# Will this change to a Trainium2 kernel pass its check?

The kernel runs 4 model parts in a row (deberta, vae, musicgen, opt350) on the 8 cores of one Trainium2 chip. It is written with Tile and Bass and kept as a source tree under src/, which a build step joins into one file. The check builds it, runs it in the instruction-level simulator with the race detector on, and compares the outputs with a reference. The source before the change passes.

## The change

~~~diff
--- a/src/common/exchange.py
+++ b/src/common/exchange.py
@@ -1,42 +1,61 @@
+from dataclasses import dataclass
 from concourse import mybir
 from concourse.replica_groups import get_cc_xor_peer_info
 from src.common import order
 from src.common.kit import CORES
 GROUP = [list(range(CORES))]
 NODE = 128
-def gather(kit, dst, src, pattern):
-    _broadcast(kit, dst, src, repeat=pattern)
-def scatter(kit, dst, src, pattern):
-    _broadcast(kit, dst, src, rearrange=pattern)
-def gather_each(kit, parts):
-    with kit.tc.collective(replica_groups=GROUP, shared_outs=[d for d, _, _ in parts], sems=len(parts)) as cc:
+@dataclass
+class Land:
+    buf: str
+    copy: int = 0
+    shape: tuple = None
+    rows: int = 128
+class Post:
+    def __init__(self, kit, meetings):
+        self.kit, self.todo, self.now = kit, list(meetings), None
+        self.open()
+    def open(self):
+        if not self.todo or not self.todo[0][1]:
+            return
+        name, lands = self.todo.pop(0)
+        tiles = [self.kit.sb(l.buf, copy=l.copy, shape=l.shape) for l in lands]
+        aps = [t[0 : l.rows] for t, l in zip(tiles, lands)]
+        guard = self.kit.tc.collective(replica_groups=GROUP, shared_outs=aps, sems=len(aps))
+        self.now = name, tiles, aps, guard, guard.__enter__()
+    def gather(self, name, *parts):
+        return self._send(name, "repeat", parts)
+    def scatter(self, name, *parts):
+        return self._send(name, "rearrange", parts)
+    def _send(self, name, how, parts):
+        now, tiles, aps, guard, cc = self.now
+        assert now == name, (now, name)
         incs = [
-            cc.remote_dma_broadcast_einops(dst, src, remote_sem=sem, repeat=pattern) for sem, (dst, src, pattern) in zip(cc.sems, parts)
+            cc.remote_dma_broadcast_einops(dst, src, remote_sem=sem, **{how: pattern})
+            for sem, dst, (src, pattern) in zip(cc.sems, aps, parts)
         ]
-        for sem, inc, (dst, _, _) in zip(cc.sems, incs, parts):
+        for sem, inc, dst in zip(cc.sems, incs, aps):
             cc.wait_inc(sem, inc, acquire=[dst])
-def _broadcast(kit, dst, src, **how):
-    with kit.tc.collective(replica_groups=GROUP, shared_outs=[dst], sems=1) as cc:
-        (sem,) = cc.sems
-        inc = cc.remote_dma_broadcast_einops(dst, src, remote_sem=sem, **how)
-        cc.wait_inc(sem, inc, acquire=[dst])
-def to_root(kit, land, sends, stream, gate):
-    with kit.tc.collective(replica_groups=GROUP, shared_outs=land, sems=1, stream=stream) as cc:
-        (sem,) = cc.sems
-        for arm in kit.tc.SwitchCoreId([mybir.EngineType.Pool], n=NODE):
-            rank = arm.logical % CORES
-            if rank:
-                to = get_cc_xor_peer_info(arm.logical, rank)
-                for dst, src in sends(rank):
-                    dma = cc.remote_dma(
-                        dst, src, remote_sem=sem, pid=to.peer_pid, routing_id=to.peer_routing_id, dma_engine_mask=to.peer_dma_mask
-                    )
-                    order.after(kit, dma, gate, "send to rank 0 late")
-            else:
-                cc.wait_entry_barrier(synchronizes=[])
-                peers = range(1, CORES)
-                engines = [get_cc_xor_peer_info(arm.logical ^ r, r).peer_dma_mask.bit_count() for r in peers]
-                cc.wait_inc(sem, sum(e * len(sends(r)) for e, r in zip(engines, peers)), acquire=land)
+        guard.__exit__(None, None, None)
+        self.open()
+        return tiles
+    def to_root(self, name, land, sends, gate):
+        assert self.todo.pop(0) == (name, ())
+        with self.kit.tc.collective(replica_groups=GROUP, shared_outs=land, sems=1, stream=name) as cc:
+            (sem,) = cc.sems
+            for arm in self.kit.tc.SwitchCoreId([mybir.EngineType.Pool], n=NODE):
+                rank = arm.logical % CORES
+                if rank:
+                    to = get_cc_xor_peer_info(arm.logical, rank)
+                    route = dict(pid=to.peer_pid, routing_id=to.peer_routing_id, dma_engine_mask=to.peer_dma_mask)
+                    for dst, src in sends(rank):
+                        order.after(self.kit, cc.remote_dma(dst, src, remote_sem=sem, **route), gate, "send to rank 0 late")
+                else:
+                    cc.wait_entry_barrier(synchronizes=[])
+                    peers = range(1, CORES)
+                    engines = [get_cc_xor_peer_info(arm.logical ^ r, r).peer_dma_mask.bit_count() for r in peers]
+                    cc.wait_inc(sem, sum(e * len(sends(r)) for e, r in zip(engines, peers)), acquire=land)
+        self.open()
 def at_root(kit, stores, gate):
     for arm in kit.tc.SwitchCoreId([mybir.EngineType.SP], n=NODE):
         if arm.logical % CORES == 0:
--- a/src/common/groupnorm.py
+++ b/src/common/groupnorm.py
@@ -1,8 +1,7 @@
-from src.common import exchange
 from src.common.kit import ALU, AX, CORES, P
 def stats(kit, stat, t, x):
     kit.nc.vector.bn_stats(stat[:, t, 0:6], x)
-def send(kit, stat, shift, half, ends, ex, everyone, also=()):
+def send(kit, name, stat, shift, half, ends, ex, also=()):
     nc = kit.nc
     tiles = stat.shape[1]
     pairs = stat.rearrange("p t (e v) -> p t e v", v=3)
@@ -15,7 +14,7 @@
     nc.vector.tensor_add(ex[:, :, 0:2], stat[:, :, 1:3], stat[:, :, 4:6])
     for i, e in enumerate(ends or ()):
         nc.gpsimd.tensor_copy(ex[:, :, 2 + i : 3 + i], e)
-    exchange.gather_each(kit, [(everyone[:], ex, "R p t v -> S p R t v"), *also])
+    return kit.post.gather(name, (ex, "R p t v -> S p R t v"), *also)
 def affine(kit, everyone, scratch, group, gain, bias, eps, mhalf, bank, meanwhile):
     nc = kit.nc
     tiles = everyone.shape[2]
--- a/src/deberta/attention.py
+++ b/src/deberta/attention.py
@@ -1,4 +1,3 @@
-from src.common import exchange
 from src.common.events import Events
 from src.common.kit import ACT, ALU, BF16, F32
 from src.deberta import biases
@@ -130,6 +129,5 @@
     with kit.tc.tile_critical(name="d_attention", done=done):
         p.run()
         p.ev.close(done, p.tiles())
-    recv = kit.state["d_recv"] = kit.sb("d_recv")
-    exchange.scatter(kit, recv[:], p.send[:], "R p S t c -> S p R t c")
+    (kit.state["d_recv"],) = kit.post.scatter("d_mix", (p.send[:], "R p S t c -> S p R t c"))
 
--- a/src/deberta/output.py
+++ b/src/deberta/output.py
@@ -22,7 +22,7 @@
     y, small = kit.state["d_yn"], kit.state["d_ys"]
     land, tiny = kit.sb("d_land"), kit.sb("d_tiny")
     kit.state.update(d_land=land, d_tiny=tiny)
-    exchange.to_root(kit, [land[:], tiny[:]], lambda r: [(land[:, r, :], y[:]), (tiny[16 * r : 16 * r + 16], small[0:16])], "y0", gate)
+    kit.post.to_root("y0", [land[:], tiny[:]], lambda r: [(land[:, r, :], y[:]), (tiny[16 * r : 16 * r + 16], small[0:16])], gate)
 def store(kit, gate):
     out = kit.outs[0]
     y, small, land, tiny = (kit.state[n] for n in ("d_yn", "d_ys", "d_land", "d_tiny"))
--- a/src/deberta/plan.py
+++ b/src/deberta/plan.py
@@ -28,7 +28,7 @@
         Buf("d_PT", (KB, 128), BF16, "d_attn", "d_attn", copies=4),
         Buf("d_st", (4,), F32, "d_attn", "d_attn", copies=4),
         Buf("d_send", (8, 2, 80), BF16, "d_attn", "d_mix"),
-        Buf("d_recv", (8, 2, 80), BF16, "d_attn", "d_mix"),
+        Buf("d_recv", (8, 2, 80), BF16, "d_load", "d_mix"),
         Buf("d_wo", (4, 2, D), BF16, "d_load", "d_mix"),
         Buf("d_up", (KT, FF), BF16, "d_load", "d_ffn"),
         Buf("d_down", (FT, D), BF16, "d_load", "d_ffn"),
--- a/src/musicgen/attention.py
+++ b/src/musicgen/attention.py
@@ -1,4 +1,4 @@
-from src.common import exchange, norms, warm
+from src.common import norms, warm
 from src.common.kit import ACT, ALU, AX, BF16
 from src.common.matmul import accumulate
 from src.musicgen.config import EPS, KT
@@ -57,9 +57,9 @@
     o = kit.bank(3, [128, 128], name="o")
     for h in range(2):
         nc.tensor.matmul(o[64 * h : 64 * h + 64, :], v[:, 64 * h : 64 * h + 64], PT[:, h, :], start=True, stop=True)
-    mixT, mixes = kit.sb("m_mixT", copy=i), kit.sb("m_mixes", copy=i)
+    mixT = kit.sb("m_mixT", copy=i)
     nc.vector.tensor_copy(mixT[:], o[:])
-    exchange.gather(kit, mixes[:], mixT[:], "R p c -> S p R c")
+    (mixes,) = kit.post.gather(f"m_mix{i}", (mixT[:], "R p c -> S p R c"))
     meanwhile()
     warm.up(kit, 6, 8)
     return mixes
--- a/src/musicgen/ffn.py
+++ b/src/musicgen/ffn.py
@@ -1,4 +1,4 @@
-from src.common import exchange, norms, warm
+from src.common import norms, warm
 from src.common.kit import ACT, ALU
 from src.common.matmul import accumulate
 from src.musicgen.attention import norm_T
@@ -13,21 +13,21 @@
         accumulate(nc, ps[:, f, :], ((st["m_up"][:, k, 128 * f : 128 * f + 128], hT[:, k, :]) for k in range(KT)))
     nc.scalar.activation(hid[:], ps[:], ACT.Gelu_apprx_tanh)
     norms.table(kit)
-    part, parts = kit.sb("m_part"), kit.sb("m_parts")
+    part = kit.sb("m_part")
     for half in range(2):
         ps = kit.bank(4 + half, [128, 512], name="down")
         cols = slice(512 * half, 512 * half + 512)
         accumulate(nc, ps[:], ((hid[:, k, :], st["m_down"][:, k, cols]) for k in range(FT)))
         out = part[:, 4 * half : 4 * half + 4, :].rearrange("p a b -> p (a b)")
         nc.vector.scalar_tensor_tensor(out, x[:, cols], 0.125, ps[:], ALU.mult, ALU.add)
-    exchange.scatter(kit, parts[:], part[:], "R p S c -> S p R c")
+    (parts,) = kit.post.scatter("m_part", (part[:], "R p S c -> S p R c"))
     warm.up(kit, 6, 10)
     ps = kit.bank(7, [128, 128], name="sum")
     accumulate(nc, ps[:], ((kit.ident[:], parts[:, r, :]) for r in range(8)))
     total = kit.sb("m_sum")
     nc.vector.tensor_copy(total[:], ps[:])
-    y2 = st["m_y2"] = kit.sb("m_y2")
-    exchange.gather(kit, y2[:], total[:], "R p c -> S p R c")
+    (y2,) = kit.post.gather("m_sum", (total[:], "R p c -> S p R c"))
+    st["m_y2"] = y2
     warm.up(kit, 6, 12)
     nc.sync.dma_start(out=kit.outs[2][:, :], in_=y2[:].rearrange("p a b -> p (a b)"))
 
--- a/src/musicgen/layer.py
+++ b/src/musicgen/layer.py
@@ -1,8 +1,6 @@
-from src.common import exchange
 from src.musicgen import attention, ffn
 def hand_over(kit, meanwhile):
-    odd = kit.state["m_odd"] = kit.sb("m_odd")
-    exchange.gather(kit, odd[0:64], kit.state["v_y1"][1::2, :], "R p c -> S p R c")
+    (kit.state["m_odd"],) = kit.post.gather("m_odd", (kit.state["v_y1"][1::2, :], "R p c -> S p R c"))
     meanwhile()
 def run(kit, fills):
     attention.run(kit, fills)
--- a/src/musicgen/plan.py
+++ b/src/musicgen/plan.py
@@ -17,7 +17,7 @@
         Buf("m_memT", (MT, 128), BF16, "v_c1", "m_self"),
         Buf("m_shift", (128,), BF16, "d_load", "m_self"),
         Buf("m_mask", (128,), BF16, "d_load", "m_self"),
-        Buf("m_odd", (8, 512), BF16, "v_out", "m_self"),
+        Buf("m_odd", (8, 512), BF16, "v_qkv", "m_self"),
         Buf("m_x", (D,), F32, "m_self", "m_ffn", copies=2),
         Buf("m_n", (D,), BF16, "m_self", "m_ffn"),
         Buf("m_hT", (KT, 128), BF16, "m_self", "m_ffn"),
@@ -31,10 +31,10 @@
         Buf("m_P", (2, 128), BF16, "m_self", "m_cross"),
         Buf("m_PT", (2, 128), BF16, "m_self", "m_cross"),
         Buf("m_mixT", (128,), BF16, "m_self", "m_cross", copies=2),
-        Buf("m_mixes", (8, 128), BF16, "m_self", "m_cross", copies=2),
+        Buf("m_mixes", (8, 128), BF16, "v_out", "m_cross", copies=2),
         Buf("m_hid", (FT, 128), BF16, "m_ffn", "m_ffn"),
         Buf("m_part", (8, 128), BF16, "m_ffn", "m_ffn"),
-        Buf("m_parts", (8, 128), BF16, "m_ffn", "m_ffn"),
+        Buf("m_parts", (8, 128), BF16, "m_cross", "m_ffn"),
         Buf("m_sum", (128,), BF16, "m_ffn", "m_ffn"),
         Buf("m_y2", (8, 128), BF16, "m_ffn", "o_qkv"),
     ]
--- a/src/opt350/attention.py
+++ b/src/opt350/attention.py
@@ -1,4 +1,4 @@
-from src.common import exchange, norms, softmax, warm
+from src.common import norms, softmax, warm
 from src.common.kit import ALU, BF16, F32
 from src.common.matmul import accumulate
 from src.opt350.config import B, EPS, KT, PAST
@@ -52,11 +52,11 @@
     two = PT[:].rearrange("p (h b) -> p b h", h=2)
     for b in range(B):
         nc.tensor.matmul(o[:, b, :], st["o_V"][:, b, :], two[:, b, :], start=False, stop=b == B - 1)
-    mixT, mixes = kit.sb("o_mixT"), kit.sb("o_mixes")
+    mixT = kit.sb("o_mixT")
     for h in range(2):
         r = slice(64 * h, 64 * h + 64)
         nc.vector.tensor_copy(mixT[r, :], o[r, :, h])
-    exchange.gather(kit, mixes[:], mixT[:], "R p c -> S p R c")
+    (mixes,) = kit.post.gather("o_mix", (mixT[:], "R p c -> S p R c"))
     warm.up(kit, 1, 7)
     return mixes
 def layer_norm(kit, i, v, out, gain, bias):
--- a/src/opt350/ffn.py
+++ b/src/opt350/ffn.py
@@ -1,4 +1,4 @@
-from src.common import exchange, warm
+from src.common import warm
 from src.common.kit import BF16
 from src.common.matmul import accumulate
 from src.opt350.attention import layer_norm
@@ -16,9 +16,9 @@
     ps = kit.bank(2, [128, KT, B], name="down")
     for f in range(KT):
         accumulate(nc, ps[:, f, :], ((st["o_down"][:, k, 128 * f : 128 * f + 128], hid[:, k, :]) for k in range(FT)))
-    part, parts = kit.sb("o_part"), kit.sb("o_parts")
+    part = kit.sb("o_part")
     nc.vector.tensor_copy(part[:], ps[:])
-    exchange.gather(kit, parts[:], part[:], "R p k c -> S p R k c")
+    (parts,) = kit.post.gather("o_part", (part[:], "R p k c -> S p R k c"))
     warm.up(kit, 4, 10)
     v = kit.sb("o_v", copy=1)
     base = kit.sb("o_v", copy=0)
--- a/src/opt350/plan.py
+++ b/src/opt350/plan.py
@@ -25,7 +25,7 @@
         Buf("o_st", (4,), F32, "o_attn", "o_attn"),
         Buf("o_pn", (1,), F32, "o_attn", "o_attn"),
         Buf("o_mixT", (B,), BF16, "o_attn", "o_attn"),
-        Buf("o_mixes", (8, B), BF16, "o_attn", "o_attn"),
+        Buf("o_mixes", (8, B), BF16, "m_ffn", "o_attn"),
         Buf("o_v", cols, F32, "o_attn", "end", copies=2),
         Buf("o_vb", cols, BF16, "o_attn", "end", copies=2),
         Buf("o_ln", (2, B), F32, "o_attn", "end", copies=2),
--- a/src/schedule.py
+++ b/src/schedule.py
@@ -1,4 +1,5 @@
 from src.common import arena, consts, norms, order, stream
+from src.common.exchange import Land, Post
 from src.deberta import config as d_config, layer as d_layer, load as d_load, output as d_output, plan as d_plan
 from src.musicgen import config as m_config, layer as m_layer, load as m_load, plan as m_plan
 from src.opt350 import attention as o_attention, config as o_config, ffn as o_ffn, load as o_load, plan as o_plan
@@ -6,6 +7,20 @@
 STAGES = [
     "d_load", "d_qkv", "d_attn", "d_mix", "d_ffn", "d_out", "v_c1", "v_c2", "v_qkv", "v_attn", "v_out",
     "m_self", "m_cross", "m_ffn", "o_qkv", "o_attn", "end",
+]
+MEETINGS = [
+    ("d_mix", [Land("d_recv")]),
+    *((f"v_gn{i}", [Land("v_all", i, (8, 4, 4))]) for i in (0, 1)),
+    ("v_gn2", [Land("v_all", 2, (8, 4, 2)), Land("v_xs")]),
+    ("y0", ()),
+    ("m_odd", [Land("m_odd", rows=64)]),
+    ("m_mix0", [Land("m_mixes", 0)]),
+    ("y1", ()),
+    ("m_mix1", [Land("m_mixes", 1)]),
+    ("m_part", [Land("m_parts")]),
+    ("m_sum", [Land("m_y2")]),
+    ("o_mix", [Land("o_mixes")]),
+    ("o_part", [Land("o_parts")]),
 ]
 def shard_spec():
     return {**d_config.SHARDS, **v_config.SHARDS, **m_config.SHARDS, **o_config.SHARDS}
@@ -22,6 +37,7 @@
         d_layer.start(kit)
         constants(kit)
         with order.by_hand(kit):
+            kit.post = Post(kit, MEETINGS)
             d_layer.run(kit, lambda k: v_conv.take(kit, k))
             v_plan.VECS.turn(kit, 7)
             v_layer.run(kit, lambda: while_second_norm(kit))
--- a/src/vae/attention.py
+++ b/src/vae/attention.py
@@ -33,8 +33,8 @@
         moved(kit, ps, f, out, scale(f), shift(f))
 def queries(kit):
     nc, st = kit.nc, kit.state
-    xs = st["v_xs"] = kit.sb("v_xs")
-    a, b, _ = conv.norm(kit, 2, st["v_stat"][:], None, None, "g_at", "b_at", also=[(xs[:], st["v_x2b"][:], "R p t c -> S p R t c")])
+    also = [(st["v_x2b"][:], "R p t c -> S p R t c")]
+    a, b, _, (st["v_xs"],) = conv.norm(kit, 2, st["v_stat"][:], None, None, "g_at", "b_at", also=also)
     h, qT, q2, sq = kit.sb("v_h"), kit.sb("v_qT"), kit.sb("v_q2"), st["v_bias"][:, 1, :]
     affine(kit, h, st["v_x2"], a, b)
     square(kit, st["v_wq"], h, qT, lambda f: SCALE, lambda f: sq[:, f : f + 1])
--- a/src/vae/conv.py
+++ b/src/vae/conv.py
@@ -7,9 +7,8 @@
 def norm(kit, i, stat, shift, ends, gain, bias, also=(), fill=lambda: None):
     nc, mask = kit.nc, kit.state["v_mask"]
     width = 4 if ends is not None else 2
-    ex, everyone = kit.sb("v_ex", copy=i, shape=(KT, width)), kit.sb("v_all", copy=i, shape=(8, KT, width))
-    scratch = kit.sb("v_gn", copy=i)
-    groupnorm.send(kit, stat, shift, HALF, ends, ex[:], everyone, also)
+    ex, scratch = kit.sb("v_ex", copy=i, shape=(KT, width)), kit.sb("v_gn", copy=i)
+    everyone, *landed = groupnorm.send(kit, f"v_gn{i}", stat, shift, HALF, ends, ex[:], also)
     fill()
     col = scratch[:, 128:136]
     def pick():
@@ -27,7 +26,7 @@
         kit.state["v_mhalf"][:], 7, pick,
     )
     kit.mark(f"v_gn{i}", first)
-    return a, b, col.rearrange("p (s t) -> p s t", s=2)
+    return a, b, col.rearrange("p (s t) -> p s t", s=2), landed
 def halo(kit, wide, a, b, col):
     nc, mask = kit.nc, kit.state["v_mask"]
     nc.vector.tensor_mul(col, col, a.unsqueeze(1).to_broadcast([128, 2, KT]))
@@ -58,7 +57,7 @@
 def run(kit, fills):
     nc, yT, shift = kit.nc, kit.state["d_yT"], kit.sb("v_bias")
     ends = (yT[:, 0:KT, 0:1], yT[:, 0:KT, 143:144])
-    a, b, col = norm(kit, 0, kit.state["v_stat"][:], None, ends, "g_r1", "b_r1", fill=fills[0])
+    a, b, col, _ = norm(kit, 0, kit.state["v_stat"][:], None, ends, "g_r1", "b_r1", fill=fills[0])
     nc.vector.tensor_add(shift[:, 0, :], VECS.span(kit, "b_c1c", KT), VECS.span(kit, "time", KT))
     wide = kit.sb("v_wide", copy=0)
     for t in range(KT):
@@ -70,7 +69,7 @@
         groupnorm.stats(kit, stat, t, out[t][:])
         nc.scalar.activation(ends[:, :, t], out[t][:, 0:128:127], ACT.Identity, bias=shift[:, 0, t : t + 1])
     ends = (ends[:, 0, :].unsqueeze(2), ends[:, 1, :].unsqueeze(2))
-    a, b, col = norm(kit, 1, stat[:], shift[:, 0, :], ends, "g_r2", "b_r2", fill=fills[1])
+    a, b, col, _ = norm(kit, 1, stat[:], shift[:, 0, :], ends, "g_r2", "b_r2", fill=fills[1])
     wide = kit.sb("v_wide", copy=1)
     moved = shift[:, 2, :]
     nc.vector.tensor_mul(moved, shift[:, 0, :], a)
--- a/src/vae/layer.py
+++ b/src/vae/layer.py
@@ -7,7 +7,7 @@
 def send(kit, gate):
     y1, land = kit.state["v_y1"], kit.sb("v_land")
     kit.state["v_land"] = land
-    exchange.to_root(kit, [land[:]], lambda r: [(land[:, r, :], y1[:])], "y1", gate)
+    kit.post.to_root("y1", [land[:]], lambda r: [(land[:, r, :], y1[:])], gate)
 def store(kit, gate):
     out, y1, land = kit.outs[1], kit.state["v_y1"], kit.state["v_land"]
     exchange.at_root(kit, [(out[0:128, :], y1[:]), (out[128:1024, :].rearrange("(r p) c -> p r c", p=128), land[:, 1:8, :])], gate)
--- a/src/vae/plan.py
+++ b/src/vae/plan.py
@@ -19,7 +19,7 @@
         Buf("v_mhalf", (KT,), F32, "d_load", "v_qkv"),
         Buf("v_zero", (1,), F32, "d_load", "v_qkv"),
         Buf("v_ex", (KT, 4), F32, "v_c1", "v_qkv", copies=3),
-        Buf("v_all", (8, KT, 4), F32, "v_c1", "v_qkv", copies=3),
+        Buf("v_all", (8, KT, 4), F32, "d_mix", "v_qkv", copies=3),
         Buf("v_gn", (136,), F32, "v_c1", "v_out", copies=3),
         Buf("v_stat", (KT, 6), F32, "d_out", "v_qkv", copies=3),
         Buf("v_ends", (2, KT), F32, "v_c1", "v_c2"),
@@ -31,7 +31,7 @@
         Buf("v_qT", (KT, 128), BF16, "v_qkv", "v_attn"),
         Buf("v_q2", (KT, 128), BF16, "v_qkv", "v_attn"),
         Buf("v_x2b", (KT, 128), BF16, "v_c2", "v_attn"),
-        Buf("v_xs", (8, KT, 128), BF16, "v_c2", "v_attn"),
+        Buf("v_xs", (8, KT, 128), BF16, "v_c1", "v_attn"),
         Buf("v_xn", (8, C), BF16, "v_attn", "v_attn"),
         Buf("v_wkT", sq, BF16, "v_c1", "v_qkv"),
         Buf("v_P", (POS,), BF16, "v_attn", "v_attn"),
~~~

## Review

The diff opens the collectives of gathers and scatters in Post, apart from their sends, and adds a MEETINGS list after the stage list of src/schedule.py, and a Post in its run. In what order does the whole of src/schedule.py run the layers, and where does it place the sends to rank 0 against the gathers?

~~~text
$ cat -n src/schedule.py | sed -n '1,80p'
1	from src.common import arena, consts, norms, order, stream
2	from src.deberta import config as d_config, layer as d_layer, load as d_load, output as d_output, plan as d_plan
3	from src.musicgen import config as m_config, layer as m_layer, load as m_load, plan as m_plan
4	from src.opt350 import attention as o_attention, config as o_config, ffn as o_ffn, load as o_load, plan as o_plan
5	from src.vae import config as v_config, conv as v_conv, layer as v_layer, load as v_load, plan as v_plan
6	STAGES = [
7	    "d_load", "d_qkv", "d_attn", "d_mix", "d_ffn", "d_out", "v_c1", "v_c2", "v_qkv", "v_attn", "v_out",
8	    "m_self", "m_cross", "m_ffn", "o_qkv", "o_attn", "end",
9	]
10	def shard_spec():
11	    return {**d_config.SHARDS, **v_config.SHARDS, **m_config.SHARDS, **o_config.SHARDS}
12	def run(kit):
13	    bufs = consts.bufs(STAGES[0], STAGES[-1]) + d_plan.bufs() + v_plan.bufs() + m_plan.bufs() + o_plan.bufs()
14	    table = arena.plan(bufs, STAGES)
15	    sb_pool, ps_pool = arena.pools(kit.tc)
16	    with sb_pool as sb, ps_pool as ps:
17	        kit.arena = arena.Arena(kit.tc, sb, ps, table)
18	        consts.build(kit)
19	        norms.table(kit)
20	        loads = d_load.LOADS + v_load.EARLY + o_load.EARLY + v_load.LOADS + m_load.LOADS + o_load.VECTORS + o_load.FIRST + m_load.LATE + o_load.LATE
21	        kit.stream = stream.Stream(kit, loads)
22	        d_layer.start(kit)
23	        constants(kit)
24	        with order.by_hand(kit):
25	            d_layer.run(kit, lambda k: v_conv.take(kit, k))
26	            v_plan.VECS.turn(kit, 7)
27	            v_layer.run(kit, lambda: while_second_norm(kit))
28	            d_output.send(kit, kit.marks["v_s"])
29	            m_layer.hand_over(kit, lambda: m_load.memory(kit))
30	            fills = [while_self_gathers, after_self, while_cross_gathers, after_cross]
31	            m_layer.run(kit, [lambda f=f: f(kit) for f in fills])
32	            o_attention.take_rows(kit)
33	            d_output.store(kit, kit.marks["o_in"])
34	            o_attention.run(kit)
35	            v_layer.store(kit, kit.marks["o_mix"])
36	            o_ffn.run(kit)
37	def constants(kit):
38	    v_load.constants(kit)
39	    m_load.constants(kit)
40	    o_load.constants(kit)
41	def while_second_norm(kit):
42	    d_output.rows(kit)
43	    m_plan.VECS.turn(kit, 5)
44	def while_self_gathers(kit):
45	    kit.stream.issue("o_wo", gate=kit.marks["m_in"])
46	    o_load.turn_keys(kit)
47	def after_self(kit):
48	    kit.stream.issue("m_wco", gate=kit.marks["m_mix0"])
49	    v_layer.send(kit, kit.marks["m_mix0"])
50	def while_cross_gathers(kit):
51	    o_plan.VECS.turn(kit, 0)
52	def after_cross(kit):
53	    kit.stream.issue("o_down", gate=kit.marks["m_mix1"])
~~~

src/schedule.py lines 25 to 36 run the four layers in turn; the send for y0 is line 28 and that for y1 is line 49, inside the musicgen fills. Buffer ranges in the plan hunks are names of stages passed to arena.plan at line 14. How does src/common/arena.py place buffers, and what does it check when one is taken?

~~~text
$ cat -n src/common/arena.py | sed -n '1,75p'
1	from dataclasses import dataclass
2	from concourse import mybir
3	import concourse.bass as bass
4	from src.common.kit import F32, P
5	LIMIT = 207 * 1024
6	ALIGN = 64
7	@dataclass
8	class Buf:
9	    name: str
10	    shape: tuple
11	    dtype: object
12	    first: str
13	    last: str
14	    copies: int = 1
15	    offset: int = -1
16	    def bytes(self):
17	        n = mybir.dt.size(self.dtype)
18	        for d in self.shape:
19	            n *= d
20	        return -(-n // ALIGN) * ALIGN
21	def _first_fit(bufs, at):
22	    placed, offsets = [], {}
23	    for b in bufs:
24	        lo, hi, need = at[b.first], at[b.last], b.bytes() * b.copies
25	        assert lo <= hi, b.name
26	        busy = sorted((offsets[o.name], offsets[o.name] + o.bytes() * o.copies) for o in placed if at[o.first] <= hi and at[o.last] >= lo)
27	        off = 0
28	        for s, e in busy:
29	            if off + need <= s:
30	                break
31	            off = max(off, e)
32	        offsets[b.name] = off
33	        placed.append(b)
34	    return max(offsets[b.name] + b.bytes() * b.copies for b in bufs), offsets
35	def plan(bufs, stages):
36	    at = {s: i for i, s in enumerate(stages)}
37	    size, span = (lambda b: b.bytes() * b.copies), (lambda b: at[b.last] - at[b.first])
38	    keys = [lambda b: (-size(b), at[b.first]), lambda b: (-span(b), -size(b)), lambda b: -size(b) * (1 + span(b)), lambda b: (at[b.first], -size(b))]
39	    top, offsets = min((_first_fit(sorted(bufs, key=k), at) for k in keys), key=lambda r: r[0])
40	    assert top <= LIMIT, f"SBUF plan needs {top} bytes of {LIMIT}"
41	    for b in bufs:
42	        b.offset = offsets[b.name]
43	    return {b.name: b for b in bufs}
44	class Arena:
45	    def __init__(self, tc, sb_pool, ps_pool, table):
46	        self.tc, self.sb_pool, self.ps_pool, self.table = tc, sb_pool, ps_pool, table
47	        self.count = 0
48	    def sb(self, name, copy=0, shape=None, dtype=None):
49	        b = self.table[name]
50	        assert copy < b.copies
51	        self.count += 1
52	        return self.sb_pool.tile(
53	            [P, *(shape or b.shape)], dtype or b.dtype, name=f"{name}_{self.count}", offset=b.offset + copy * b.bytes()
54	        )
55	    def bank(self, first, shape, dtype=F32, name="ps"):
56	        self.count += 1
57	        return self.ps_pool.tile(list(shape), dtype, name=f"{name}_{self.count}", offset=first * 2048)
58	def pools(tc):
59	    return (
60	        tc.tile_pool(name="sb", bufs=1),
61	        tc.tile_pool(name="ps", bufs=1, space=bass.MemoryType.PSUM),
62	    )
~~~

arena.py lines 21 to 34 let two buffers share bytes only when their stage ranges are disjoint; line 53 takes a fixed offset, and the shown lines add no check of use. The diff calls kit.tc.collective in Post.open, before the send. Where in lib/concourse is collective defined, with its entry barrier and wait_inc?

~~~text
$ grep -rnE 'def collective|entry_barrier|class .*Collective|def wait_inc|def remote_dma|shared_outs|exit_barrier' lib/concourse
(library or docs, not printed)
~~~

The grep pointed to lib/concourse/tile.py line 603 for TileCollectiveContext, with wait_inc at 727 and the entry wait called at 938 and 949. What contract does that class state for entering early?

~~~text
$ cat -n lib/concourse/tile.py | sed -n '603,682p'
(library or docs, not printed)
~~~

Where do the stage ranges of the opt350 and musicgen buffers lie, as lifetimes ending at v_qkv, v_out, m_ffn or o_attn decide who shares bytes with the early landing tiles?

~~~text
$ grep -rnE 'Buf\("[mo]_|Buf\("v_(land|y|x|w|at)' src
src/opt350/plan.py:10:        *(Buf("o_w" + n, (KT, 128), BF16, "v_attn", "o_qkv") for n in ("q", "k", "v")),
src/opt350/plan.py:11:        Buf("o_wo", (KT, D), BF16, "v_attn", "o_attn"),
src/opt350/plan.py:12:        Buf("o_up", (KT, FF), BF16, "v_attn", "end"),
src/opt350/plan.py:13:        Buf("o_down", (FT, D), BF16, "v_attn", "end"),
src/opt350/plan.py:14:        Buf("o_bv", (128,), BF16, "v_attn", "o_qkv"),
src/opt350/plan.py:15:        Buf("o_K", (B, 128), BF16, "d_attn", "m_cross"),
src/opt350/plan.py:16:        Buf("o_V", (B, 128), BF16, "d_attn", "o_attn"),
src/opt350/plan.py:17:        Buf("o_KT", (B, 129), BF16, "m_self", "o_attn"),
src/opt350/plan.py:18:        Buf("o_Q", (B, 64), BF16, "d_load", "o_attn"),
src/opt350/plan.py:19:        Buf("o_vs", (128,), BF16, "d_load", "o_attn"),
src/opt350/plan.py:20:        Buf("o_diag", (B, 2), BF16, "d_load", "o_attn"),
src/opt350/plan.py:21:        Buf("o_new", (B, 2), BF16, "o_attn", "o_attn"),
src/opt350/plan.py:22:        Buf("o_xT", cols, BF16, "o_qkv", "end"),
src/opt350/plan.py:23:        Buf("o_P", (129,), BF16, "o_attn", "o_attn"),
src/opt350/plan.py:24:        Buf("o_PT", (64,), BF16, "o_attn", "o_attn"),
src/opt350/plan.py:25:        Buf("o_st", (4,), F32, "o_attn", "o_attn"),
src/opt350/plan.py:26:        Buf("o_pn", (1,), F32, "o_attn", "o_attn"),
src/opt350/plan.py:27:        Buf("o_mixT", (B,), BF16, "o_attn", "o_attn"),
src/opt350/plan.py:28:        Buf("o_mixes", (8, B), BF16, "o_attn", "o_attn"),
src/opt350/plan.py:29:        Buf("o_v", cols, F32, "o_attn", "end", copies=2),
src/opt350/plan.py:30:        Buf("o_vb", cols, BF16, "o_attn", "end", copies=2),
src/opt350/plan.py:31:        Buf("o_ln", (2, B), F32, "o_attn", "end", copies=2),
src/opt350/plan.py:32:        Buf("o_x1", cols, BF16, "o_attn", "end"),
src/opt350/plan.py:33:        Buf("o_hf", (FT, B), F32, "o_attn", "end"),
src/opt350/plan.py:34:        Buf("o_hid", (FT, B), BF16, "o_attn", "end"),
src/opt350/plan.py:35:        Buf("o_part", cols, BF16, "o_attn", "end"),
src/opt350/plan.py:36:        Buf("o_parts", (8, *cols), BF16, "o_attn", "end"),
src/opt350/plan.py:37:        Buf("o_y3T", cols, BF16, "end", "end"),
src/opt350/plan.py:38:        Buf("o_y3", (D,), BF16, "end", "end"),
src/musicgen/plan.py:8:        *(Buf("m_w" + n, (KT, 128), BF16, "d_ffn", "m_self") for n in ("q", "k", "v")),
src/musicgen/plan.py:9:        Buf("m_wo", (KT, D), BF16, "d_ffn", "m_self"),
src/musicgen/plan.py:10:        Buf("m_wcq", (KT, 128), BF16, "d_ffn", "m_cross"),
src/musicgen/plan.py:11:        Buf("m_wck", (MT, 128), BF16, "d_ffn", "m_cross"),
src/musicgen/plan.py:12:        Buf("m_wcv", (MT, 128), BF16, "d_ffn", "m_cross"),
src/musicgen/plan.py:13:        Buf("m_wco", (KT, D), BF16, "v_c1", "m_cross"),
src/musicgen/plan.py:14:        Buf("m_up", (KT, 512), BF16, "d_ffn", "m_ffn"),
src/musicgen/plan.py:15:        Buf("m_down", (FT, D), BF16, "d_ffn", "m_ffn"),
src/musicgen/plan.py:16:        Buf("m_mem", (MEM,), BF16, "d_ffn", "m_self"),
src/musicgen/plan.py:17:        Buf("m_memT", (MT, 128), BF16, "v_c1", "m_self"),
src/musicgen/plan.py:18:        Buf("m_shift", (128,), BF16, "d_load", "m_self"),
(74 lines in all)
~~~

The opt350 ranges of plan.py lines 10 to 38 were shown, the vae and deberta ranges were not. Which ranges do the vae buffers have, against v_all from d_mix and v_xs from v_c1?

~~~text
$ grep -rnE 'Buf\("[vd]_|Buf\("d|Buf\(.*for|"v_c[12]"|"d_out"|^    *(sq|cols|wide).*=' src/vae/plan.py
8:    sq = (KT, C)
10:        Buf("v_c1", (3, *sq), BF16, "d_attn", "v_c1"),
11:        Buf("v_c2", (3, *sq), BF16, "d_attn", "v_c2"),
12:        Buf("v_wq", sq, BF16, "d_ffn", "v_qkv"),
13:        Buf("v_wk", sq, BF16, "d_ffn", "v_qkv"),
14:        Buf("v_wv", sq, BF16, "d_ffn", "v_out"),
15:        Buf("v_wo", sq, BF16, "d_ffn", "v_out"),
16:        Buf("v_bo", (C,), BF16, "d_ffn", "v_out"),
17:        Buf("v_mask", (18,), F32, "d_load", "v_c2"),
18:        Buf("v_group", (128,), F32, "d_load", "v_qkv"),
19:        Buf("v_mhalf", (KT,), F32, "d_load", "v_qkv"),
20:        Buf("v_zero", (1,), F32, "d_load", "v_qkv"),
21:        Buf("v_ex", (KT, 4), F32, "v_c1", "v_qkv", copies=3),
22:        Buf("v_all", (8, KT, 4), F32, "v_c1", "v_qkv", copies=3),
23:        Buf("v_gn", (136,), F32, "v_c1", "v_out", copies=3),
24:        Buf("v_stat", (KT, 6), F32, "d_out", "v_qkv", copies=3),
25:        Buf("v_ends", (2, KT), F32, "v_c1", "v_c2"),
26:        Buf("v_wide", (KT, 130), BF16, "v_c1", "v_c2", copies=2),
27:        Buf("v_x2", (KT, 128), F32, "v_c2", "v_out"),
28:        Buf("v_x2n", (C,), F32, "v_c2", "v_out"),
29:        Buf("v_h", (KT, 128), BF16, "v_qkv", "v_qkv"),
30:        Buf("v_bias", (4, KT), F32, "v_c1", "v_qkv"),
31:        Buf("v_qT", (KT, 128), BF16, "v_qkv", "v_attn"),
32:        Buf("v_q2", (KT, 128), BF16, "v_qkv", "v_attn"),
33:        Buf("v_x2b", (KT, 128), BF16, "v_c2", "v_attn"),
34:        Buf("v_xs", (8, KT, 128), BF16, "v_c2", "v_attn"),
35:        Buf("v_xn", (8, C), BF16, "v_attn", "v_attn"),
36:        Buf("v_wkT", sq, BF16, "v_c1", "v_qkv"),
37:        Buf("v_P", (POS,), BF16, "v_attn", "v_attn"),
38:        Buf("v_PT", (8, 128), BF16, "v_attn", "v_attn"),
39:        Buf("v_st", (4,), F32, "v_attn", "v_attn"),
40:        Buf("v_mixT", (KT, 128), BF16, "v_attn", "v_out", copies=2),
41:        Buf("v_y1", (C,), BF16, "v_out", "end"),
42:        Buf("v_land", (8, C), BF16, "v_out", "end"),
~~~

In src/deberta/plan.py, also in the diff, which buffers end before v_c1, as src/schedule.py line 42 runs d_output.rows during the second norm?

~~~text
$ cat -n src/deberta/plan.py | sed -n '1,60p'
1	from src.common.arena import Buf
2	from src.common.kit import BF16, F32
3	from src.common.vectors import Pack, whole
4	from src.deberta.config import COLS, D, FF, FT, H, KB, KT, S, T_COLS
5	VECS = Pack("d_vecs", "d_load", "d_out", [
6	    whole("o", "deberta_b_o", KT), whole("g_a", "deberta_g_a", KT), whole("b_a", "deberta_b_a", KT),
7	    whole("up", "deberta_b_up", FT), whole("down", "deberta_b_down", KT), whole("g_m", "deberta_g_m", KT), whole("b_m", "deberta_b_m", KT),
8	])
9	def bufs():
10	    return VECS.bufs() + [
11	        Buf("d_heads", (64,), BF16, "d_load", "d_qkv"),
12	        Buf("d_early", (7,), F32, "d_load", "d_attn"),
13	        Buf("d_xn", (D,), BF16, "d_load", "d_qkv", copies=KB),
14	        Buf("d_xT", (KT, S), BF16, "d_load", "d_qkv"),
15	        Buf("d_wq", (KT, 192), BF16, "d_load", "d_qkv"),
16	        Buf("d_wk", (KT, 192), BF16, "d_load", "d_qkv"),
17	        Buf("d_w2", (KT, 128), BF16, "d_load", "d_qkv", copies=2),
18	        Buf("d_QT2", (640,), BF16, "d_qkv", "d_attn"),
19	        Buf("d_wv", (KT, 192), BF16, "d_load", "d_qkv"),
20	        Buf("d_T", (H, T_COLS), BF16, "d_load", "d_attn"),
21	        Buf("d_xo", (2, D), BF16, "d_load", "d_attn"),
22	        Buf("d_xoT", (KT, COLS), BF16, "d_load", "d_mix"),
23	        Buf("d_QT", (2, 640), BF16, "d_qkv", "d_attn"),
24	        Buf("d_KT", (2, S), BF16, "d_qkv", "d_attn"),
25	        Buf("d_V", (KB, 192), BF16, "d_qkv", "d_attn"),
26	        Buf("d_P", (S,), BF16, "d_attn", "d_attn", copies=3),
27	        Buf("d_neg", (S,), F32, "d_attn", "d_attn", copies=2),
28	        Buf("d_PT", (KB, 128), BF16, "d_attn", "d_attn", copies=4),
29	        Buf("d_st", (4,), F32, "d_attn", "d_attn", copies=4),
30	        Buf("d_send", (8, 2, 80), BF16, "d_attn", "d_mix"),
31	        Buf("d_recv", (8, 2, 80), BF16, "d_attn", "d_mix"),
32	        Buf("d_wo", (4, 2, D), BF16, "d_load", "d_mix"),
33	        Buf("d_up", (KT, FF), BF16, "d_load", "d_ffn"),
34	        Buf("d_down", (FT, D), BF16, "d_load", "d_ffn"),
35	        Buf("d_v", (KT, COLS), F32, "d_mix", "d_out"),
36	        Buf("d_vb", (KT, COLS), BF16, "d_mix", "d_out"),
37	        Buf("d_sq", (KT, COLS), BF16, "d_mix", "d_out"),
38	        Buf("d_mean", (COLS,), F32, "d_mix", "d_out"),
39	        Buf("d_rstd", (COLS,), F32, "d_mix", "d_out"),
40	        Buf("d_x1", (COLS,), BF16, "d_mix", "d_out", copies=KT),
41	        Buf("d_hid", (FT, COLS), BF16, "d_ffn", "d_ffn"),
42	        Buf("d_yT", (KT, COLS), BF16, "d_ffn", "m_self"),
43	        Buf("d_yn", (D,), BF16, "v_c1", "end"),
44	        Buf("d_ys", (2, D), BF16, "v_c1", "end"),
45	        Buf("d_land", (8, D), BF16, "v_c1", "end"),
46	        Buf("d_tiny", (2, D), BF16, "v_c1", "end"),
47	    ]
~~~

The hunk at src/deberta/output.py holds the sends of y0. Which tiles does its function rows read or write after the second norm has been sent and v_xs would be taken?

~~~text
$ cat -n src/deberta/output.py | sed -n '1,35p'
1	from src.common import exchange
2	from src.common.kit import BF16
3	from src.deberta.config import KT
4	def rows(kit):
5	    nc, yT = kit.nc, kit.state["d_yT"]
6	    cols = yT[:].rearrange("p k (hf c) -> p k hf c", hf=2)
7	    y, small = kit.sb("d_yn"), kit.sb("d_ys")
8	    for half in range(2):
9	        at = slice(384 * half, 384 * half + 384)
10	        ps = kit.bank(5, [128, 3, 128], BF16, "yT")
11	        for j in range(3):
12	            for hf in range(2):
13	                nc.tensor.transpose(ps[64 * hf : 64 * hf + 64, j, :], cols[:, 3 * half + j, hf, 0:64], kit.ident[:])
14	        nc.vector.tensor_copy(y[:, at], ps[:].rearrange("p a b -> p (a b)"))
15	        ps = kit.bank(6, [128, 2, 3, 128], BF16, "ysT")
16	        for j in range(3):
17	            for hf in range(2):
18	                nc.tensor.transpose(ps[0:16, hf, j, :], cols[:, 3 * half + j, hf, 64:80], kit.ident[:])
19	        nc.scalar.copy(small[0:16, :, at], ps[0:16].rearrange("p h a b -> p h (a b)"))
20	    kit.state.update(d_yn=y, d_ys=small)
21	def send(kit, gate):
22	    y, small = kit.state["d_yn"], kit.state["d_ys"]
23	    land, tiny = kit.sb("d_land"), kit.sb("d_tiny")
24	    kit.state.update(d_land=land, d_tiny=tiny)
25	    exchange.to_root(kit, [land[:], tiny[:]], lambda r: [(land[:, r, :], y[:]), (tiny[16 * r : 16 * r + 16], small[0:16])], "y0", gate)
26	def store(kit, gate):
27	    out = kit.outs[0]
28	    y, small, land, tiny = (kit.state[n] for n in ("d_yn", "d_ys", "d_land", "d_tiny"))
29	    lines = out[0:256, :].rearrange("(b hf q) c -> b q hf c", b=2, hf=2)
30	    exchange.at_root(kit, [
31	        (out[256:384, :], y[:]),
32	        (out[384:1280, :].rearrange("(r p) c -> p r c", p=128), land[:, 1:8, :]),
33	        (lines[0, 0:16], small[0:16]),
34	        (lines[0, 16:64], tiny[16:64]),
35	        (lines[1], tiny[64:128]),
~~~

The function rows uses d_yT, ending m_self, and d_yn and d_ys, ending end; these overlap v_xs in stage, so the arena separates them. Next, MEETINGS puts y1 between m_mix0 and m_mix1 while src/schedule.py line 49 sends it in a fill. Where does src/musicgen/attention.py, named in the diff, call each fill against its two gathers?

~~~text
$ cat -n src/musicgen/attention.py | sed -n '50,110p'
50	    for h in range(2):
51	        nc.vector.tensor_scalar_mul(prob[:, h, :], prob[:, h, :], st[:, 4 + h : 5 + h])
52	    ps = kit.bank(2, [128, 2, 128], BF16, "pT")
53	    for h in range(2):
54	        nc.tensor.transpose(ps[:, h, :], prob[:, h, :], kit.ident[:])
55	    PT = kit.sb("m_PT")
56	    nc.vector.tensor_copy(PT[:], ps[:])
57	    o = kit.bank(3, [128, 128], name="o")
58	    for h in range(2):
59	        nc.tensor.matmul(o[64 * h : 64 * h + 64, :], v[:, 64 * h : 64 * h + 64], PT[:, h, :], start=True, stop=True)
60	    mixT, mixes = kit.sb("m_mixT", copy=i), kit.sb("m_mixes", copy=i)
61	    nc.vector.tensor_copy(mixT[:], o[:])
62	    exchange.gather(kit, mixes[:], mixT[:], "R p c -> S p R c")
63	    meanwhile()
64	    warm.up(kit, 6, 8)
65	    return mixes
66	def project(kit, i, mixes, w, x, twice):
67	    nc = kit.nc
68	    out = kit.sb("m_x", copy=1 - i)
69	    for half in range(2):
70	        ps = kit.bank(6 + half, [128, 512], name="wo")
71	        cols = slice(512 * half, 512 * half + 512)
72	        mms = accumulate(nc, ps[:], ((mixes[:, k, :], w[:, k, cols]) for k in range(KT)))
73	        if half == 0:
74	            kit.mark(f"m_mix{i}", mms[0])
75	        nc.vector.tensor_add(out[:, cols], ps[:], x[:, 0:512] if twice else x[:, cols])
76	    warm.up(kit, 2, 10)
77	    return out
78	def run(kit, fills):
79	    st = kit.state
80	    ps = rows_in(kit)
81	    warm.up(kit, 2, 8)
82	    hT = norm_T(kit, 0, ps, 512, "g_a", "b_a")
83	    x = kit.sb("m_x")
84	    kit.nc.scalar.copy(x[:, 0:512], ps[:])
85	    qT, kT, v = kit.sb("m_qT"), kit.sb("m_kT"), kit.sb("m_v")
86	    heads(kit, st["m_wq"], hT, 2, qT, 0.125)
87	    heads(kit, st["m_wk"], hT, 3, kT)
88	    ps = kit.bank(6, [128, 128], name="v")
89	    accumulate(kit.nc, ps[:], ((hT[:, k, :], st["m_wv"][:, k, :]) for k in range(KT)))
90	    kit.nc.scalar.copy(v[:], ps[:])
91	    mixes = attend(kit, 0, qT, kT, v, st["m_mask"], fills[0])
92	    x = project(kit, 0, mixes, st["m_wo"], x, True)
93	    fills[1]()
94	    hT = norm_T(kit, 1, x, 1024, "g_c", "b_c")
95	    qT = kit.sb("m_qT")
96	    heads(kit, st["m_wcq"], hT, 2, qT, 0.125)
97	    mixes = attend(kit, 1, qT, st["m_ckT"], st["m_cv"], None, fills[2])
98	    st["m_x"] = project(kit, 1, mixes, st["m_wco"], x, False)
99	    fills[3]()
~~~

Lines 91 to 99 run fills[0] inside the first attend, fills[1] with y1 before the second attend, so MEETINGS matches: m_mix0, y1, m_mix1. Stage m_self at line 92 still reads m_wo before m_parts is opened. The collectives sit in order.by_hand; what does src/common/order.py reorder, and how are gates enforced?

~~~text
$ cat -n src/common/order.py | sed -n '1,60p'
1	from contextlib import contextmanager
2	from concourse import mybir
3	def _ins(x):
4	    return x if isinstance(x, mybir.Instruction) else x.ins
5	def _dep(kit, later, earlier, kind, why):
6	    info = mybir.DependencyInfo(kind, mybir.DependencyReason.DATA)
7	    kit.tc.add_manual_dep(_ins(later), _ins(earlier).name, info, reason=why)
8	def after(kit, later, earlier, why="hand order"):
9	    if earlier is not None:
10	        _dep(kit, later, earlier, mybir.DependencyClass.Sync, why)
11	def behind(kit, later, earlier, why="hand order"):
12	    if earlier is not None and not kit.by_hand:
13	        _dep(kit, later, earlier, mybir.DependencyClass.NoSync, why)
14	@contextmanager
15	def by_hand(kit, *engines):
16	    e = mybir.EngineType
17	    names = {"pe": e.PE, "dve": e.DVE, "act": e.Activation, "pool": e.Pool, "sp": e.SP}
18	    with kit.tc.manual_schedule(engines={names[n] for n in engines or names}):
19	        kit.by_hand = True
20	        yield
21	        kit.by_hand = False
~~~

The diff opens d_mix before the tile_critical in src/deberta/attention.py. What lies in that section, and which tiles does it list as done before the send of d_mix?

~~~text
$ cat -n src/deberta/attention.py | sed -n '96,135p'
96	    def exp(self, u):
97	        a, ev, st = self.kit.nc.scalar, self.ev, self.st[u % 4]
98	        ev.wait(a, "cm", u + 1)
99	        ev.mark("exp", a.activation(self.prob[u % 3][:], self.neg[u % 2][:], ACT.Exp, bias=st[:, 0:1], scale=-1.0, accum_out=st[:, 1:2]))
100	    def move_high(self, u):
101	        a, ev = self.kit.nc.scalar, self.ev
102	        ev.wait(a, "t1", u + 1)
103	        ev.mark("e1", a.copy(self.turned[u % 4][:, SPLIT:, :], self.high[:]))
104	    def run(self):
105	        at = lambda u: 0 <= u < N
106	        ending = {pair[-1]: p for p, pair in enumerate(PAIRS)}
107	        self.scores(0)
108	        for k in range(N + 3):
109	            p = ending.get(k - 3)
110	            if p is not None:
111	                self.mix(p)
112	            for f, u in ((self.turn, k - 2), (self.scores, k + 1)):
113	                at(u) and f(u)
114	            for f, u in ((self.divide, k - 2), (self.move_scores, k), (self.move_low, k - 2)):
115	                at(u) and f(u)
116	            if p is not None:
117	                self.put(p)
118	            for f, u in ((self.exp, k - 1), (self.move_high, k - 2)):
119	                at(u) and f(u)
120	        self.keep_warm(20)
121	    def tiles(self):
122	        st = self.kit.state
123	        inputs = [st[n] for n in ("d_QT", "d_QT2", "d_KT", "d_T", "d_V", "d_early")] + [self.kit.anti, self.kit.ident, self.kit.ones, self.kit.filler]
124	        own = [*self.score, self.low, self.high, *self.neg, *self.prob, *self.turned, *self.st, self.send]
125	        return {"oev": inputs + own}
126	def run(kit):
127	    kit.state["d_send"] = kit.sb("d_send")
128	    kit.nc.vector.memset(kit.state["d_send"][64:128, :, 1, :], 0.0)
129	    p, done = Pipeline(kit), {}
130	    with kit.tc.tile_critical(name="d_attention", done=done):
131	        p.run()
132	        p.ev.close(done, p.tiles())
133	    recv = kit.state["d_recv"] = kit.sb("d_recv")
134	    exchange.scatter(kit, recv[:], p.send[:], "R p S t c -> S p R t c")
~~~

From the earlier pointer to lib/concourse/tile.py at line 727, what does wait_inc require of sends?

~~~text
$ cat -n lib/concourse/tile.py | sed -n '727,806p'
(library or docs, not printed)
~~~

By order.py lines 15 to 21 all five named engines run under a manual schedule, so Pool follows program order; the section at lines 130 to 132 shows no send, and the scatter of d_mix follows at line 134. The wait_inc text in tile.py has the call follow the sends that this core itself makes as part of the arrivals being announced. Left open by the lines read: the arena's exact offsets and total, and whether tile_critical accepts an open collective. Does the changed kernel pass the check?

## Verdict

1. The change takes the landing tiles of gathers and scatters and opens their collectives ahead of their own sends: d_mix when Post is built, the others after the previous exchange. y0 and y1 are still opened at their sends.
2. Shared bytes: arena.py lines 21-34 separate overlapping stage ranges. The diff starts d_recv at d_load, v_all at d_mix, v_xs at v_c1, m_odd at v_qkv, m_mixes at v_out, m_parts at m_cross and o_mixes at m_ffn, each no later than its new opening. m_y2 opens in m_ffn and o_parts in o_attn. The function rows, run in the second norm, uses d_yT, d_yn and d_ys, whose ranges overlap v_xs. m_wo is read at musicgen/attention.py line 92, before m_parts opens.
3. Order: schedule.py lines 28, 29 and 49 with attention.py lines 91-97 give y0, m_odd, m_mix0, y1, m_mix1, as in MEETINGS. Post opens nothing ahead of y0 or y1, so no collective is open across them.
4. Counts: the sequence of collectives is unchanged. Early signals likely do not mix.
5. Blocking: Pool may stall sooner, but the sends being awaited stand ahead of the next ready signal on each core. The gates for y0 and y1 are earlier marks. No cycle was found.
6. Open: exact SBUF offsets and the 207 KiB total, and tile_critical inside an open collective. Memory weighs most; the added spans are mostly small, so a pass is likely.

Forecast: passes.

## The check

~~~text
tile_stack_deberta_vae_musicgen_opt350.py: 41 modules, 1674 lines
Relative error of output 0 in the simulator: 3.255e-03
Relative error of output 1 in the simulator: 4.102e-03
Relative error of output 2 in the simulator: 4.824e-03
Relative error of output 3 in the simulator: 1.053e-02
1 passed
~~~

## What the pass rests on

The check passed, so offsets and the section inside an open collective held. The choice that looks weightiest is that a landing tile may be taken before the previous landing is read, as with v_all for v_gn0 and v_gn1. How does Tile treat a tile taken at bytes of a tile that later code still reads?

~~~text
$ grep -rnE 'waiting for tile slot|offset=.*overlap|overlap.*(tile|release)|already released|after (it was |its )?release|used after|implicit(ly)? release' lib/concourse
(library or docs, not printed)
~~~

In docs, what is said about a tile that is used after a later tile has taken its bytes, or about waiting for slots?

~~~text
$ grep -rnE 'tile slot|offset=|deadlock|released' docs
(library or docs, not printed)
~~~

The search in docs pointed to trainium-docs/programming-models/02-tile.md line 48, which says that hand-placed tiles may overlap and that Tile adds waits at the first write. What does that passage say of a later use of the older tile?

~~~text
$ cat -n docs/trainium-docs/programming-models/02-tile.md | sed -n '44,70p'
(library or docs, not printed)
~~~

The passage at line 48 shows that the first write of the newer tile waits for the last use of the older, which becomes a cycle if that use needs something queued behind it. In groupnorm.py, whose affine is in a diff hunk, which engines read everyone, and what stands ahead of those reads on Pool?

~~~text
$ cat -n src/common/groupnorm.py | sed -n '5,60p'
5	    nc = kit.nc
6	    tiles = stat.shape[1]
7	    pairs = stat.rearrange("p t (e v) -> p t e v", v=3)
8	    mean, dev = pairs[:, :, :, 1], pairs[:, :, :, 2]
9	    if shift is not None:
10	        nc.vector.tensor_add(mean, mean, shift.unsqueeze(2).to_broadcast([P, tiles, 2]))
11	    sq = pairs[:, :, :, 0]
12	    nc.vector.tensor_mul(sq, mean, mean)
13	    nc.vector.scalar_tensor_tensor(dev, dev, 1.0 / half, sq, ALU.mult, ALU.add)
14	    nc.vector.tensor_add(ex[:, :, 0:2], stat[:, :, 1:3], stat[:, :, 4:6])
15	    for i, e in enumerate(ends or ()):
16	        nc.gpsimd.tensor_copy(ex[:, :, 2 + i : 3 + i], e)
17	    return kit.post.gather(name, (ex, "R p t v -> S p R t v"), *also)
18	def affine(kit, everyone, scratch, group, gain, bias, eps, mhalf, bank, meanwhile):
19	    nc = kit.nc
20	    tiles = everyone.shape[2]
21	    cols = lambda i: scratch[:, i * tiles : (i + 1) * tiles]
22	    total = scratch[:, 8 * tiles : 10 * tiles].rearrange("p (t v) -> p t v", v=2)
23	    mean, var, a, b = (cols(i) for i in range(4))
24	    first = nc.vector.tensor_reduce(total, everyone[:, :, :, 0:2].rearrange("p r t v -> p t v r"), AX.X, ALU.add)
25	    ps = kit.bank(bank, [P, tiles, 2], name="gn")
26	    nc.tensor.matmul(ps[:], group, total, start=True, stop=True)
27	    meanwhile()
28	    nc.vector.tensor_copy(mean, ps[:, :, 0])
29	    nc.vector.tensor_mul(var, ps[:, :, 0], mean)
30	    nc.vector.tensor_sub(var, ps[:, :, 1], var)
31	    nc.vector.tensor_scalar(var, var, 0.0, eps, ALU.max, ALU.add)
32	    nc.gpsimd.tensor_tensor(var, var, mhalf, ALU.pow)
33	    nc.vector.tensor_mul(a, var, gain)
34	    nc.vector.scalar_tensor_tensor(b, mean, -1.0, a, ALU.mult, ALU.mult)
35	    nc.vector.tensor_add(b, b, bias)
36	    return a, b, first
~~~

In groupnorm.py lines 24 to 32 vector reads everyone before the Pool instruction at line 32; the copies of v_all have bytes of their own, by arena.py line 53. The landing of v_gn0 is opened after the d_mix send, before the rest of the deberta layer. Which deberta and norm lines put work on Pool behind that opening?

~~~text
$ grep -rnE 'gpsimd|kit\.sb\("d_(v|vb|sq|mean|rstd|x1|hid|yT)"' src
src/opt350/load.py:20:    nc.gpsimd.memset(Q[:], 0.0)
src/opt350/load.py:21:    nc.gpsimd.memset(vs[:], 0.0)
src/deberta/ffn.py:14:    x1 = kit.state["d_x1"] = [kit.sb("d_x1", copy=k) for k in range(KT)]
src/deberta/ffn.py:30:        self.x1, self.up_w, self.down_w, self.hid = st["d_x1"], st["d_up"], st["d_down"], kit.sb("d_hid")
src/deberta/ffn.py:75:    yT = kit.state["d_yT"] = kit.sb("d_yT")
src/musicgen/load.py:15:    nc.gpsimd.memset(mask[:], 0.0)
src/musicgen/load.py:16:    nc.gpsimd.affine_select(out=mask[:], in_=mask[:], pattern=[[-1, 128]], base=0, channel_multiplier=1, compare_op=ALU.is_ge, fill=-HUGE)
src/vae/load.py:21:    nc.gpsimd.memset(group[:], 1.0 / 256)
src/vae/load.py:24:        nc.gpsimd.affine_select(out=g, in_=g, pattern=[[step, 8], [0, 16]], base=base, channel_multiplier=mult, compare_op=ALU.is_ge, fill=0.0)
src/common/consts.py:14:    nc.gpsimd.memset(t, 0.0)
src/common/consts.py:15:    nc.gpsimd.affine_select(out=t, in_=t, pattern=[[step, n]], base=base, channel_multiplier=1, compare_op=ALU.not_equal, fill=1.0)
src/common/groupnorm.py:16:        nc.gpsimd.tensor_copy(ex[:, :, 2 + i : 3 + i], e)
src/common/groupnorm.py:32:    nc.gpsimd.tensor_tensor(var, var, mhalf, ALU.pow)
src/common/norms.py:61:    nc.gpsimd.tensor_tensor(st[:, 2:3], st[:, 2:3], minus_half, ALU.pow)
~~~

The grep shows no gpsimd line in src/deberta itself; src/deberta/ffn.py lines 14, 30 and 75 take d_x1, d_hid and d_yT. Those takes likely follow the landing of v_gn0. Does the kernel still pass if v_all is reserved from v_c1, while Post takes its copy 0 after the d_mix send?

The range of v_all from d_mix keeps the landing of v_gn0, now taken before deberta mixing and ffn, off bytes that those stages use. With the old start, v_c1, the arena may place it on d_v, d_hid or another tile of d_mix to d_out. Its ready signal would go first, and a later write of such a tile would wait for the last read of the landing, which needs the deberta output. That is a cycle, which Tile's scheduler should report at the build. Where the arena places v_all is not known from the lines read.

~~~diff
--- a/src/vae/plan.py
+++ b/src/vae/plan.py
@@ -19,7 +19,7 @@
         Buf("v_mhalf", (KT,), F32, "d_load", "v_qkv"),
         Buf("v_zero", (1,), F32, "d_load", "v_qkv"),
         Buf("v_ex", (KT, 4), F32, "v_c1", "v_qkv", copies=3),
-        Buf("v_all", (8, KT, 4), F32, "d_mix", "v_qkv", copies=3),
+        Buf("v_all", (8, KT, 4), F32, "v_c1", "v_qkv", copies=3),
         Buf("v_gn", (136,), F32, "v_c1", "v_out", copies=3),
         Buf("v_stat", (KT, 6), F32, "d_out", "v_qkv", copies=3),
         Buf("v_ends", (2, KT), F32, "v_c1", "v_c2"),
~~~

Deadlock at the build is likely: Tile's scheduler likely stops with a message on tile slots or releases, with v_all or a deberta tile on its bytes; the 8 cores should not run.

~~~text
tile_stack_deberta_vae_musicgen_opt350.py: 41 modules, 1674 lines
Relative error of output 0 in the simulator: 3.255e-03
Relative error of output 1 in the simulator: 4.102e-03
Relative error of output 2 in the simulator: 4.824e-03
Relative error of output 3 in the simulator: 1.053e-02
1 passed
~~~

The kernel passed with v_all reserved from v_c1, so that placement closed no cycle and the stage range alone proved nothing. In src/deberta/plan.py line 35 gives d_v as F32, (KT, COLS), from d_mix to d_out. Does the kernel stop when the v_gn0 landing lies on the bytes of d_v by name?

Post takes the landing of v_gn0 right after the d_mix send, so its bytes must be free from then until the group norm reads them. This patch puts that landing on the bytes of d_v, reserved from d_mix to d_out, with the same type and a smaller shape. The ready signal comes first on those bytes; the later write of d_v then waits for the last read of the landing, and that read needs the deberta output made from d_v. The source before the change took this landing only in the norm, after the deberta layer. The cycle should stop Tile's scheduler at the build.

~~~diff
--- a/src/schedule.py
+++ b/src/schedule.py
@@ -10,7 +10,7 @@
 ]
 MEETINGS = [
     ("d_mix", [Land("d_recv")]),
-    *((f"v_gn{i}", [Land("v_all", i, (8, 4, 4))]) for i in (0, 1)),
+    *((f"v_gn{i}", [Land(("d_v", "v_all")[i], i if i else 0, (8, 4, 4))]) for i in (0, 1)),
     ("v_gn2", [Land("v_all", 2, (8, 4, 2)), Land("v_xs")]),
     ("y0", ()),
     ("m_odd", [Land("m_odd", rows=64)]),
~~~

Deadlock at the build is likely: Tile's scheduler should stop with a message on tile slots or releases, likely naming a d_v tile; the 8 cores should not run.

~~~text
tile_stack_deberta_vae_musicgen_opt350.py: 41 modules, 1674 lines
E   concourse.bass_interp.DeadlockException: Deadlock detected!
E   Tile o_wq_274_2939 (needed by I-4128, InstRemoteWaitInc from src/common/stream.py:31) is waiting for a slot of tag 'offset=95744 bytes=2048 bufs=1 align_bytes=32' of pool 'sb' (bufs=1); live tiles on the bytes of that tag's free slots: v_c2_82_562.
E   Tile d_v_119_1388 (needed by I-1407, InstTensorScalarPtr from src/common/norms.py:16) is waiting for a slot of tag 'offset=104448 bytes=3840 bufs=1 align_bytes=32' of pool 'sb' (bufs=1); live tiles on the bytes of that tag's free slots: d_v_103_1314.
E   If tiles on the same bytes must be live at the same time, give one of them other bytes, for example with offset= or a larger ring window.
Core 0 deadlocked waiting for tile slot o_wq_274_2939 (space=SB, bytes=262144, tag=Some("offset=95744 bytes=2048 bufs=1 align_bytes=32_sb_95")) in I-4128
Core 0 deadlocked waiting for tile slot d_v_119_1388 (space=SB, bytes=491520, tag=Some("offset=104448 bytes=3840 bufs=1 align_bytes=32_sb_95")) in I-1407
(cores stuck: [0]; every core's waits and its program are in check.log)
1 failed
~~~

## Why

Post takes the v_gn0 landing right after the d_mix send. As v_all it has bytes apart from d_v, since their stage ranges overlap (src/common/arena.py line 26), and the check passed. With that landing on d_v's bytes, the build stopped: d_v_119_1388, needed by src/common/norms.py:16, waited on the live tile d_v_103_1314, presumably the landing, whose reader needs deberta's output. The runs do not test the other new ranges.

The first try slipped in expecting v_all, reserved from v_c1, to land on a tile that deberta still writes. Disjoint ranges permit sharing but do not force it; the kernel passed, and the offset was not printed.

In these runs the build failed with the v_gn0 landing on d_v's bytes, taken before deberta wrote d_v, and the check passed with that landing in v_all.

Read before the verdict: src/schedule.py:1-80, src/common/arena.py:1-75, lib/concourse/tile.py:603-682, src/deberta/plan.py:1-60, src/deberta/output.py:1-35, src/musicgen/attention.py:50-110, src/common/order.py:1-60, src/deberta/attention.py:96-135, lib/concourse/tile.py:727-806.
